# Will this change to a Trainium2 kernel pass its check?

The kernel runs 4 model parts in a row (aimv2, gmlpb, mamba370, rnnt) on the 8 cores of one Trainium2 chip. It is written with Tile and Bass and kept as a source tree under src/, which a build step joins into one file. The check builds it, runs it in the instruction-level simulator with the race detector on, and compares the outputs with a reference. The source before the change passes.

## The change

~~~diff
--- a/src/rnnt/mlp.py
+++ b/src/rnnt/mlp.py
@@ -17,9 +17,9 @@
         if out is xb:
             norm = layer_norm(env, banks, h[:], xb[:], [env.tile(f"r_ln_{n}") for n in ("c", "sq", "rs")], DK, D)
             next(norm)
-            bg("c", "sum3")
+            bg("y2", "half1 7")
             next(norm)
-            bg("c", "sum6")
+            bg("c", "sum4")
     for _ in norm:
         pass
     for d in range(DK):
@@ -28,6 +28,8 @@
         else:
             nc.vector.tensor_scalar(out=h[:, d, :], in0=h[:, d, :], scalar1=col("g_m", d), scalar2=col("b_m", d), op0=ALU.mult, op1=ALU.add)
     up(env, prm, h, hid, [banks.tile([128, T]) for _ in range(4)])
+    bg("y2", "rows")
+    env.outbox[2].store([lambda t: t[:, :]])
     bg("c", "rows1")
     for d in range(DK):
         ps = banks.tile([128, T])
--- a/src/rnnt/recur.py
+++ b/src/rnnt/recur.py
@@ -31,8 +31,8 @@
         old = state[:]
         if i < 9:
             bg("c", f"down{i + 1}" if i < 8 else "part_sent")
-        if i > 6:
-            bg("y2", ("half1 2", "half1 5", "rows")[i - 7])
+        if i > 7:
+            bg("y2", ("half1 2", "half1 5")[i - 8])
     use(env, LOG_EXP)
     return trail
 
--- a/src/schedule.py
+++ b/src/schedule.py
@@ -66,6 +66,5 @@
                 pass
             bg.add("y2", mamba.rest())
             rnnt.recur()
-            env.outbox[2].store([lambda t: t[:, :]])
             rnnt.finish()
 
~~~

## Review

The diff moves background steps of y2 from src/rnnt/recur.py and the store of env.outbox[2] from src/schedule.py into src/rnnt/mlp.py. What order do the steps of schedule.py have around the recur and finish calls, and where is the y2 generator added?

~~~text
$ cat -n src/schedule.py | sed -n '1,72p'
1	from itertools import chain, zip_longest
2	from concourse import mybir
3	from src.aimv2 import plan as aimv2_plan
4	from src.aimv2.emit import boxes
5	from src.aimv2.stages import Aimv2
6	from src.common import consts, vectors
7	from src.common.background import Background, warm
8	from src.common.env import Env
9	from src.common.exchange import Exchange
10	from src.common.pipeline import Pipeline
11	from src.common.sends import Outbox
12	from src.common.stream import Stream
13	from src.gmlpb import plan as gmlpb_plan
14	from src.gmlpb.stages import Gmlpb
15	from src.mamba370 import plan as mamba_plan
16	from src.mamba370.stages import Mamba
17	from src.rnnt import plan as rnnt_plan
18	from src.rnnt.stages import Rnnt
19	E = mybir.EngineType
20	STAGES = "start a_norm a_qkv a_att a_oproj a_mlp a_mlp2 a_mlp3 a_down g_in g_spat g_out m_in m_mix m_out r_in r_rec r_mlp end".split()
21	REMOTE = "got_ab got_c h2_ab part_got0 part_got1 g_side_all g_got h2_c_all m_h_all m_x_rows m_got sums_c".split()
22	def run(tc, ins, outs):
23	    bufs = consts.BUFS | aimv2_plan.bufs() | gmlpb_plan.bufs() | mamba_plan.bufs() | rnnt_plan.bufs()
24	    with Env(tc, ins, outs, STAGES, bufs) as env:
25	        env.stream, env.background, env.pipeline = Stream(env), Background(), Pipeline(env)
26	        env.y0_boxes, env.outbox = boxes(env), {i: Outbox(env, f"y{i}", outs[i][:, :]) for i in (1, 2, 3)}
27	        bg = env.background
28	        env.exchange = Exchange(env, REMOTE, [o.box for o in (*env.y0_boxes.values(), *env.outbox.values())], 20)
29	        with env.exchange.open(), tc.manual_schedule(engines={E.PE, E.Activation, E.DVE, E.SP, E.Pool}):
30	            vectors.clear_rows(env, ("aimv2", "gmlpb", "mamba", "rnnt", "long_row", "short_row", "tiny_row"))
31	            env.consts = consts.Consts(env)
32	            aimv2, gmlpb, mamba, rnnt = Aimv2(env), Gmlpb(env), Mamba(env), Rnnt(env)
33	            aimv2.attend(gmlpb.prm.load_early, lambda: [layer.prm.load_small() for layer in (gmlpb, mamba, rnnt)])
34	            gmlpb.prm.gains((5, 6, 7))
35	            aimv2.cross()
36	            stores = list(gmlpb.prm.turn_pos(range(4), (4, 5, 6, 7)))
37	            for keep in stores + list(gmlpb.prm.turn_pos((4, 5), (4, 5))):
38	                keep()
39	            gmlpb.prm.vec.turn(6)
40	            for half in (1, 0):
41	                gmlpb.prm.load_in(half)
42	            aimv2.tp.load_up()
43	            bg.add("rest", aimv2.rest())
44	            early = mamba.prm.prepare(3)
45	            aimv2.feed_forward({0: lambda: next(early), 10: lambda: next(early)})
46	            gmlpb.prm.load_out()
47	            gmlpb.norm()
48	            gmlpb.project()
49	            mamba.prm.load()
50	            gmlpb.spatial(lambda: mamba.prm.fold("conv", slice(0, 512)))
51	            gmlpb.finish(lambda: mamba.prm.fold("gate", slice(512, 768)))
52	            mamba.enter(gmlpb.rows)
53	            aimv2.tp.load_down()
54	            rnnt.prm.fetch("w_in")
55	            bg("c", "silu1")
56	            mamba.scan()
57	            rnnt.prm.fetch("w_back")
58	            bg("c", "silu2")
59	            gmlpb.emit()
60	            aimv2.first_rows()
61	            bg.finish("rest")
62	            mamba.finish()
63	            rnnt.prm.fetch("w_o")
64	            stores = chain(*(box.thirds() for box in (env.y0_boxes["ab", 0], env.y0_boxes["ab", 1], env.outbox[1])))
65	            for _ in zip_longest(rnnt.prm.fetch_slowly("w_mup", "w_mdown"), stores):
66	                pass
67	            bg.add("y2", mamba.rest())
68	            rnnt.recur()
69	            env.outbox[2].store([lambda t: t[:, :]])
70	            rnnt.finish()
~~~

schedule.py line 67 adds mamba.rest() as y2, line 68 runs recur, line 69 stores outbox[2], line 70 runs rnnt.finish. What does the whole of src/rnnt/mlp.py, the first hunk's file, do before and after its background calls, and which tiles does it use?

~~~text
$ cat -n src/rnnt/mlp.py | sed -n '1,60p'
1	from src.common.arena import BF16
2	from src.common.env import ACT, ALU
3	from src.common.norms import layer_norm
4	from src.common.tokens import seq_parts
5	from src.rnnt.config import D, DK, HT, T
6	def mlp(env, prm, trail):
7	    nc, col, banks, bg = env.nc, prm.vec.col, env.banks([0, 1, 2, 3]), env.background
8	    x, xb, h, hid, y3T = (env.tile(n) for n in ("r_x", "r_xb", "r_h", "r_hid", "y3T"))
9	    flat = trail[:].rearrange("p k i j -> p k (i j)")
10	    ps = banks.tile([128, DK, T])
11	    for d in range(DK):
12	        for k in range(DK):
13	            nc.tensor.matmul(ps[:, d, :], prm.w_o[:, k, 128 * d : 128 * d + 128], flat[:, k, :], start=k == 0, stop=k == DK - 1)
14	    for out in (xb, x):
15	        for d in range(DK):
16	            nc.vector.scalar_tensor_tensor(out=out[:, d, :], in0=ps[:, d, :], scalar=col("b_o", d), in1=env.y2T[:, d, :T], op0=ALU.add, op1=ALU.add)
17	        if out is xb:
18	            norm = layer_norm(env, banks, h[:], xb[:], [env.tile(f"r_ln_{n}") for n in ("c", "sq", "rs")], DK, D)
19	            next(norm)
20	            bg("c", "sum3")
21	            next(norm)
22	            bg("c", "sum6")
23	    for _ in norm:
24	        pass
25	    for d in range(DK):
26	        if d % 2:
27	            nc.scalar.activation(out=h[:, d, :], in_=h[:, d, :], func=ACT.Identity, scale=col("g_m", d), bias=col("b_m", d))
28	        else:
29	            nc.vector.tensor_scalar(out=h[:, d, :], in0=h[:, d, :], scalar1=col("g_m", d), scalar2=col("b_m", d), op0=ALU.mult, op1=ALU.add)
30	    up(env, prm, h, hid, [banks.tile([128, T]) for _ in range(4)])
31	    bg("c", "rows1")
32	    for d in range(DK):
33	        ps = banks.tile([128, T])
34	        for k in range(HT):
35	            nc.tensor.matmul(ps[:], prm.w_mdown[:, k, 128 * d : 128 * d + 128], hid[:, k, :], start=k == 0, stop=k == HT - 1)
36	        nc.vector.scalar_tensor_tensor(out=y3T[:, d, :], in0=ps[:], scalar=col("b_mdown", d), in1=x[:, d, :], op0=ALU.add, op1=ALU.add)
37	    return y3T
38	def up(env, prm, h, hid, tiles):
39	    nc, col = env.nc, prm.vec.col
40	    def product(m):
41	        def run(ps):
42	            for k in range(DK):
43	                ins = nc.tensor.matmul(ps[:], prm.w_mup[:, k, 128 * m : 128 * m + 128], h[:, k, :], start=k == 0, stop=k == DK - 1)
44	            return ins
45	        return run
46	    def copy(m):
47	        if m % 2:
48	            return lambda eng, ps: eng.activation(out=hid[:, m, :], in_=ps[:], func=ACT.Relu, bias=col("b_mup", m))
49	        return lambda eng, ps: eng.tensor_scalar(out=hid[:, m, :], in0=ps[:], scalar1=col("b_mup", m), scalar2=0.0, op0=ALU.add, op1=ALU.max)
50	    env.pipeline.run("mup", tiles, [(("dve", "act")[m % 2], product(m), copy(m)) for m in range(HT)], [h, hid, prm.w_mup, prm.vec.cols])
51	def emit(env, y3T, aside):
52	    nc, ps, y = env.nc, env.bank(0, [T, DK, 128], BF16), env.tile("y3")
53	    for d in range(DK):
54	        nc.tensor.transpose(out=ps[:, d, :], in_=y3T[:, d, :], identity=env.consts.ident[:])
55	    nc.vector.tensor_copy(out=y[:], in_=ps[:].rearrange("p k d -> p (k d)"))
56	    parts = seq_parts(y)
57	    env.outbox[3].send(parts, own=False)
58	    env.outbox[3].store([], parts)
59	    aside()
60	    env.outbox[3].store([lambda t: t[:, :].rearrange("(i s) d -> i s d", s=48)[:, 6:, :]])
~~~

schedule.py line 67 binds the label y2 to mamba.rest(), and the diff names the marks half1 2, half1 5, half1 7 and rows. Where are the rest generator, those marks and the users of y2 and c defined?

~~~text
$ grep -rnE 'def rest|half\{|"rows"|yield |bg\(|bg\.|background' src
src/aimv2/stages.py:1:from src.aimv2.attention import in_background, pipelined
src/aimv2/stages.py:50:        env.background.add("c", in_background(env, self.qkv, self.mix["c"], (8, 9)))
src/aimv2/stages.py:51:        env.background.add("c", self.rest_of_c())
src/aimv2/stages.py:57:    def rest(self):
src/aimv2/stages.py:59:        yield from self.mlp.project(1, (4, 5))
src/aimv2/stages.py:62:        yield "rows"
src/aimv2/stages.py:63:    def rest_of_c(self):
src/aimv2/stages.py:66:        yield "sent"
src/aimv2/stages.py:70:            yield f"oproj{len(ps)}"
src/aimv2/stages.py:71:        x2, h2 = yield from normed_aside(env, ps, self.xT["c"], self.vec, 6)
src/aimv2/stages.py:72:        yield from self.tp.run(x2, h2)
src/aimv2/stages.py:75:            yield f"rows{half}"
src/aimv2/norm_in.py:4:from src.common.background import warm
src/aimv2/mlp.py:14:    yield f"{name}a"
src/aimv2/mlp.py:16:    yield name
src/aimv2/mlp.py:44:                env.background("c", C_STEPS[m])
src/aimv2/mlp.py:51:        env.background("c", "x2")
src/aimv2/mlp.py:52:        env.background("rest", "products2")
src/aimv2/mlp.py:61:            yield f"products{m}"
src/aimv2/mlp.py:70:        yield "swap"
src/aimv2/mlp.py:72:        yield "sum"
src/aimv2/mlp_tp.py:21:        yield "h2_sent"
src/aimv2/mlp_tp.py:29:                        yield f"up{4 * m + 2 * j + k // 4 + 1}"
src/aimv2/mlp_tp.py:30:            yield from silu_times(env, hid[:n, m, :], env.tile("act_c")[:n], *(p[:n].rearrange("p r c -> p (r c)") for p in ps), name=f"silu{m}")
src/aimv2/mlp_tp.py:37:            yield f"down{d + 1}"
src/aimv2/mlp_tp.py:40:        yield "part_sent"
src/aimv2/mlp_tp.py:44:            yield f"sum{r + 1}"
src/aimv2/mlp_tp.py:46:        yield "y0"
src/aimv2/attention.py:69:        yield n, n and blocks[n - 1].sent
src/aimv2/attention.py:72:    yield n + 1, b.sent
src/aimv2/attention.py:73:def in_background(env, qkv, mix, tiles):
src/aimv2/attention.py:78:        yield f"scores{i}"
src/aimv2/attention.py:80:        yield f"exp{i}"
src/aimv2/attention.py:82:        yield f"turn{i}"
src/aimv2/attention.py:86:        yield f"values{i}"
src/aimv2/attention.py:89:        yield f"head{i}"
src/aimv2/oproj.py:13:        yield ps
src/aimv2/oproj.py:40:    yield "x2"
src/aimv2/oproj.py:44:    yield "total"
src/aimv2/oproj.py:46:    yield "rs"
(72 lines in all)
~~~

The grep cut at 40 lines before reaching any mamba370 line, so the marks of y2 remain unseen; mlp_tp.py lines 37 to 46 gives c marks down, part_sent, sum and y0. Where in src/mamba370/out.py are the yields, and the banks, tiles and outbox uses?

~~~text
$ grep -rnE 'def |yield|bank|tile\(|outbox' src/mamba370/out.py
9:    def __init__(self, env, prm, got, x):
10:        self.env, self.prm, self.x, self.y2T = env, prm, x, env.tile("y2T")
11:        sq, self.rs = env.tile("m_sq"), env.tile("m_rs_o")
12:        flat, self.scaled = got[:].rearrange("p r c n -> p (r c) n"), env.tile("m_scaled")
16:        rms_scale(env, env.bank(0, [128, A])[:], sq[:], self.rs[:], flat, KT, INNER)
17:    def half(self, j):
18:        nc, ps, y = self.env.nc, self.env.bank(1 if j == 0 else 7, [128, DK, A]), self.env.tile("m_y")
24:                    yield f"half{j} {2 * d + k // 8}"
29:def emit(env, y2T):
30:    nc, ps, y = env.nc, env.bank(7, [A, OUT // 128, 128], BF16), env.tile("y2")
34:    env.outbox[2].send(seq_parts(y))
~~~

out.py line 24 yields half{j} marks, line 18 puts half 1 on bank 7, line 30 puts emit on bank 7 and line 34 sends outbox[2]. Which instructions lie between the yields, and which tiles do they read and write on which engines?

~~~text
$ cat -n src/mamba370/out.py | sed -n '1,40p'
1	from src.common.arena import BF16
2	from src.common.env import ALU
3	from src.common.norms import rms_scale
4	from src.common.tables import LOG_EXP, use
5	from src.common.tokens import A, seq_parts
6	from src.mamba370.config import DK, INNER, OUT
7	KT = INNER // 128
8	class OutProj:
9	    def __init__(self, env, prm, got, x):
10	        self.env, self.prm, self.x, self.y2T = env, prm, x, env.tile("y2T")
11	        sq, self.rs = env.tile("m_sq"), env.tile("m_rs_o")
12	        flat, self.scaled = got[:].rearrange("p r c n -> p (r c) n"), env.tile("m_scaled")
13	        use(env, LOG_EXP)
14	        gains = prm.vec.cols[:, prm.vec.base["g_o"] : prm.vec.base["g_o"] + KT]
15	        env.nc.vector.tensor_tensor(out=self.scaled[:], in0=flat, in1=gains.unsqueeze(2).to_broadcast([128, KT, A]), op=ALU.mult)
16	        rms_scale(env, env.bank(0, [128, A])[:], sq[:], self.rs[:], flat, KT, INNER)
17	    def half(self, j):
18	        nc, ps, y = self.env.nc, self.env.bank(1 if j == 0 else 7, [128, DK, A]), self.env.tile("m_y")
19	        for d in range(DK):
20	            at = 128 * (DK * j + d)
21	            for k in range(KT):
22	                nc.tensor.matmul(ps[:, d, :], self.prm.w_o[k][:, at : at + 128], self.scaled[:, k, :], start=k == 0, stop=k == KT - 1)
23	                if k % 8 == 7:
24	                    yield f"half{j} {2 * d + k // 8}"
25	        ins = nc.vector.tensor_tensor(out=y[:], in0=ps[:], in1=self.rs[:].unsqueeze(1).to_broadcast([128, DK, A]), op=ALU.mult)
26	        if j == 0:
27	            self.env.stream.hold(ins)
28	        nc.vector.tensor_tensor(out=self.y2T[:, DK * j : DK * j + DK, :], in0=y[:], in1=self.x[:], op=ALU.add)
29	def emit(env, y2T):
30	    nc, ps, y = env.nc, env.bank(7, [A, OUT // 128, 128], BF16), env.tile("y2")
31	    for d in range(OUT // 128):
32	        nc.tensor.transpose(out=ps[:, d, :], in_=y2T[:, d, :], identity=env.consts.ident[:])
33	    nc.scalar.copy(out=y[:], in_=ps[:].rearrange("p k d -> p (k d)"))
34	    env.outbox[2].send(seq_parts(y))
~~~

The tiles y2, m_y, m_scaled and m_rs_o come from out.py lines 11 to 30, and r_ln_c, r_hid, y3T from mlp.py. In which stages does the mamba370 plan place the m_ ones?

~~~text
$ grep -rnE . src/mamba370/plan.py
1:from src.common import vectors
2:from src.common.arena import BF16, F32, Buf
3:from src.mamba370.config import DK, MYH, OUT, PACK, T, TAPS, TILES, VAL, W_O, WIDTH
4:def bufs():
5:    sp = {f"m_sp{i}": Buf([128, TILES, MYH], F32, "m_in", "m_in") for i in range(2)}
6:    return sp | vectors.bufs("mamba", 40, "a_norm", "a_oproj", "r_rec") | {
7:        "m_raw": Buf([128, 2, DK, WIDTH], BF16, "g_in", "g_out"),
8:        "m_raw_dt": Buf([128, 2, DK, MYH], BF16, "a_norm", "m_in"),
9:        "m_low_dt": Buf([128, DK, MYH], F32, "a_oproj", "a_mlp2", 2),
10:        "m_low": Buf([128, 512], F32, "g_spat", "g_out", 2),
11:        "m_w_conv": Buf([128, DK, 512], BF16, "g_spat", "m_in"),
12:        "m_w_gate": Buf([128, DK, 256], BF16, "g_spat", "m_in"),
13:        "m_w_dt": Buf([128, DK, MYH], BF16, "a_oproj", "m_in"),
14:        "m_diag": Buf([128, 4, TAPS, 128], BF16, "a_oproj", "m_in"),
15:        "m_heads": Buf([128, 3, MYH], F32, "a_oproj", "m_mix"),
16:        "tiny_row": Buf([128, 3 * MYH], BF16, "start", "m_in"),
17:        "m_skip": Buf([128, 2, 128], BF16, "a_oproj", "m_mix"),
18:        "m_w_o0": Buf([128, W_O[0], OUT], BF16, "m_in", "r_rec"),
19:        "m_w_o1": Buf([128, W_O[1], OUT], BF16, "m_in", "r_rec"),
20:        "m_h_sq": Buf([128, DK, 64], BF16, "m_in", "m_in"),
21:        "m_rs": Buf([128, 64], F32, "m_in", "m_in"),
22:        "m_h": Buf([128, DK, 64], BF16, "m_in", "m_in"),
23:        "m_h_all": Buf([128, 8, DK, 64], BF16, "start", "m_in"),
24:        "m_x_rows": Buf([64, 512], BF16, "start", "m_out"),
25:        "m_u": Buf([128, 4, 3 + T], BF16, "m_in", "m_mix"),
26:        "m_gate": Buf([128, 2, T], BF16, "m_in", "m_mix"),
27:        "m_dt": Buf([128, TILES, MYH], F32, "m_in", "m_mix"),
28:        "m_da": Buf([128, TILES, MYH], BF16, "m_in", "m_mix"),
29:        "m_run_r": Buf([128, TILES, MYH], F32, "m_in", "m_mix"),
30:        "m_cb": Buf([128, PACK], BF16, "m_in", "m_mix"),
31:        "m_vdt": Buf([128, TILES, VAL], BF16, "m_in", "m_mix"),
32:        "m_after": Buf([128, MYH, TILES, 128], BF16, "m_in", "m_mix"),
33:        "m_fade": Buf([128, PACK], BF16, "m_mix", "m_mix", 3),
34:        "m_send": Buf([128, 8, 2, 64], BF16, "m_mix", "m_out"),
35:        "m_got": Buf([128, 8, 2, 64], BF16, "start", "r_rec"),
36:        "m_scaled": Buf([128, 16, 64], BF16, "m_out", "r_rec"),
37:        "m_sq": Buf([128, 16, 64], BF16, "m_out", "m_out"),
38:        "m_rs_o": Buf([128, 64], F32, "m_out", "r_rec"),
39:        "m_x": Buf([128, DK, 64], BF16, "m_mix", "r_rec"),
40:        "m_y": Buf([128, 4, 64], F32, "m_out", "r_rec", 2),
(43 lines in all)
~~~

mlp.py line 8 takes r_x, r_xb, r_h, r_hid and y3T by name from the environment. With which stage spans does the rnnt plan, imported at schedule.py line 17, place them?

~~~text
$ cat -n src/rnnt/plan.py | sed -n '1,60p'
1	from src.common import vectors
2	from src.common.arena import BF16, F32, Buf
3	from src.rnnt.config import D, DK, HID, HT, SEQS, STEPS, T
4	def bufs():
5	    b = vectors.bufs("rnnt", 32, "a_norm", "r_in", "end")
6	    for key, k, n, born, dies in (("w_in", DK, 1536, "m_in", "r_in"), ("w_back", DK, 1536, "m_mix", "r_rec"), ("w_o", DK, D, "m_out", "end"), ("w_mup", DK, HID, "m_out", "end"), ("w_mdown", HT, D, "m_out", "end")):
7	        b[f"r_{key}"] = Buf([128, k, n], BF16, born, dies)
8	    for key in ("state", "r", "z", "n", "d"):
9	        b[f"r_{key}"] = Buf([128, DK, SEQS], F32, "r_rec", "r_rec", 2)
10	    for gate in "rz":
11	        b[f"r_drive_{gate}"] = Buf([128, 2, STEPS, DK, SEQS], BF16, "r_in", "r_rec")
12	    return b | {
13	        "r_h0": Buf([SEQS, D], BF16, "a_norm", "r_in"),
14	        "r_h0T": Buf([128, DK, SEQS], BF16, "r_in", "r_rec"),
15	        "r_trail": Buf([128, DK, STEPS, SEQS], BF16, "r_rec", "end"),
16	        "r_x": Buf([128, DK, T], F32, "r_mlp", "end"),
17	        "r_xb": Buf([128, DK, T], BF16, "r_mlp", "r_mlp"),
18	        "r_h": Buf([128, DK, T], BF16, "r_mlp", "r_mlp"),
19	        "r_hid": Buf([128, HT, T], BF16, "r_mlp", "end"),
20	        "r_ln_c": Buf([128, DK, T], BF16, "r_mlp", "r_mlp"),
21	        "r_ln_sq": Buf([128, DK, T], BF16, "r_mlp", "r_mlp"),
22	        "r_ln_rs": Buf([128, T], F32, "r_mlp", "r_mlp"),
23	        "y3T": Buf([128, DK, T], BF16, "r_mlp", "end"),
24	        "y3": Buf([T, D], BF16, "r_mlp", "end"),
25	    }
~~~

Out.py lines 22 to 28 read w_o, m_scaled, m_rs_o, m_x and write m_y; mamba370/plan.py lines 18, 19, 36, 38, 39 and 40 end them at r_rec, while rnnt/plan.py lines 16 to 24 start r_x to y3 at r_mlp. How does src/common/arena.py, imported there, use the spans?

~~~text
$ cat -n src/common/arena.py | sed -n '1,80p'
1	from dataclasses import dataclass
2	from math import prod
3	from concourse import mybir
4	BF16, F32 = mybir.dt.bfloat16, mybir.dt.float32
5	LIMIT, BANK = 208 * 1024, 2048
6	@dataclass
7	class Buf:
8	    shape: list
9	    dtype: object
10	    born: str
11	    dies: str
12	    slots: int = 1
13	    @property
14	    def bytes(self):
15	        size = prod(self.shape[1:]) * (2 if self.dtype == BF16 else 4)
16	        return (size + 31) // 32 * 32 * self.slots
17	def first_fit(bufs, stages, key):
18	    at, done = {}, []
19	    for name, b in sorted(bufs.items(), key=key):
20	        lo, hi = stages.index(b.born), stages.index(b.dies)
21	        assert lo <= hi, name
22	        off = 0
23	        for o, size, l, h in sorted(done):
24	            if l <= hi and lo <= h and o < off + b.bytes and off < o + size:
25	                off = o + size
26	        at[name] = off
27	        done.append((off, b.bytes, lo, hi))
28	    return max(o + s for o, s, _, _ in done), at
29	def place(bufs, stages):
30	    span = lambda b: stages.index(b.dies) - stages.index(b.born) + 1
31	    keys = [lambda kv: (-kv[1].bytes, kv[0]), lambda kv: (-kv[1].bytes * span(kv[1]), kv[0]), lambda kv: (-span(kv[1]), -kv[1].bytes, kv[0])]
32	    keys += [lambda kv: (kv[1].bytes < 4096, -span(kv[1]), -kv[1].bytes, kv[0]), lambda kv: (kv[1].bytes < 8192, stages.index(kv[1].born), -kv[1].bytes, kv[0])]
33	    keys += [lambda kv, e=e: (-kv[1].bytes * span(kv[1]) ** e, kv[0]) for e in (0.25, 0.5, 0.75, 1.5, 2.0)]
34	    keys += [lambda kv, b=b: (kv[1].bytes < b, stages.index(kv[1].born), -kv[1].bytes, kv[0]) for b in (2048, 4096, 11000, 16000)]
35	    keys += [lambda kv, b=b: (kv[1].bytes < b, stages.index(kv[1].dies), -kv[1].bytes, kv[0]) for b in (2048, 4096, 8192, 11000, 16000)]
36	    top, at = min((first_fit(bufs, stages, k) for k in keys), key=lambda r: r[0])
37	    assert top <= LIMIT, f"SBUF plan needs {top} of {LIMIT} bytes"
38	    return at
39	class Arena:
40	    def __init__(self, env, stages, bufs):
41	        self.bufs, self.at, self.count = bufs, place(bufs, stages), {}
42	        self.sbuf, self.psum = env.pool("arena"), env.psum_pool("banks")
43	    def tile(self, name, shape=None):
44	        b, n = self.bufs[name], self.count.get(name, 0)
45	        self.count[name] = n + 1
46	        off = self.at[name] + b.bytes // b.slots * (n % b.slots)
47	        return self.sbuf.tile(list(shape or b.shape), b.dtype, offset=off, name=f"{name}_{n}")
48	    def bank(self, i, shape, dtype=F32):
49	        n = self.count[i] = self.count.get(i, 0) + 1
50	        return self.psum.tile(list(shape), dtype, offset=BANK * i, name=f"bank{i}_{n}")
51	class Banks:
52	    def __init__(self, arena, banks):
53	        self.arena, self.banks, self.n = arena, list(banks), 0
54	    def tile(self, shape, dtype=F32):
55	        self.n += 1
56	        return self.arena.bank(self.banks[(self.n - 1) % len(self.banks)], shape, dtype)
~~~

Where does src/common/env.py, which mlp.py calls through env.tile and env.banks, allocate the tile and free another?

~~~text
$ cat -n src/common/env.py | sed -n '1,80p'
1	from contextlib import ExitStack
2	from concourse import mybir
3	from src.common.arena import Arena, Banks
4	ALU, ACT, AX = mybir.AluOpType, mybir.ActivationFunctionType, mybir.AxisListType
5	class Env:
6	    def __init__(self, tc, ins, outs, stages, bufs):
7	        self.tc, self.nc, self.ins, self.outs = tc, tc.nc, ins, outs
8	        self.stack, self.plan = ExitStack(), (stages, bufs)
9	    def __enter__(self):
10	        self.arena = Arena(self, *self.plan)
11	        self.tile, self.bank = self.arena.tile, self.arena.bank
12	        return self
13	    def load_pid(self):
14	        self.pid = self.nc.sync.partition_id()
15	    def __exit__(self, *exc):
16	        return self.stack.__exit__(*exc)
17	    def pool(self, name):
18	        return self.stack.enter_context(self.tc.sbuf_pool(name=name, bufs=1))
19	    def psum_pool(self, name):
20	        return self.stack.enter_context(self.tc.psum_pool(name=name, bufs=1))
21	    def banks(self, banks):
22	        return Banks(self.arena, banks)
~~~

arena.py lines 23 to 26 keep apart spans that meet, and lines 43 to 47 allocate in one pool at a fixed offset with no explicit release; r_mlp tiles may thus share bytes with tiles ending at r_rec. What does the library do on an overlapping offset, and with an access to the older tile?

~~~text
$ grep -rnE 'overlap|released|after release|use.after' docs
(library or docs, not printed)
~~~

The grep pointed to line 48 of docs/trainium-docs/programming-models/02-tile.md: tiles with offsets may overlap and the first write waits on earlier tiles, but the line was cut. What does it say of an older tile read or written after a newer tile has been written on its bytes?

~~~text
$ cat -n docs/trainium-docs/programming-models/02-tile.md | sed -n '46,54p'
(library or docs, not printed)
~~~

Which lines of src/mamba370 hold the rest generator of schedule.py line 67, the rows mark, and the spans of y2T and y2 at the end of its plan?

~~~text
$ grep -rnE '"y2T?"|"y2|def rest|"rows"|yield from|half\(|w_o|W_O ?=|^DK|^T =|, DK|y2T' src/mamba370
src/mamba370/params.py:5:from src.mamba370.config import COLS, DK, E, INNER, MYH, TAPS, VAL, W_O, WIDTH
src/mamba370/params.py:8:        self.env, self.ins, self.w_o, self.w = env, env.ins, [], {}
src/mamba370/params.py:30:        w, src, k0 = self.env.tile(f"m_w_o{part}"), self.ins["mamba370_w_o"].rearrange("(k p) d -> p k d", p=128), len(self.w_o)
src/mamba370/params.py:32:        self.w_o += [w[:, k, :] for k in range(W_O[part])]
src/mamba370/params.py:53:        nc, parts, shape = self.env.nc, [self.env.tile("m_low_dt") for _ in range(2)], [128, DK, MYH]
src/mamba370/stages.py:49:        for _ in self.out.half(0):
src/mamba370/stages.py:51:        self.env.y2T = self.out.y2T
src/mamba370/stages.py:52:    def rest(self):
src/mamba370/stages.py:53:        yield from self.out.half(1)
src/mamba370/stages.py:54:        emit(self.env, self.env.y2T)
src/mamba370/stages.py:55:        yield "rows"
src/mamba370/config.py:1:T, D, DK = 512, 512, 4
src/mamba370/config.py:8:W_O = (8, 8)
src/mamba370/norm_in.py:4:from src.mamba370.config import D, DK
src/mamba370/norm_in.py:7:    rms_scale(env, env.bank(1, [128, A])[:], sq[:], rs[:], y1T, DK, D)
src/mamba370/norm_in.py:8:    return h, env.nc.vector.tensor_tensor(out=h[:], in0=y1T, in1=rs[:].unsqueeze(1).to_broadcast([128, DK, A]), op=ALU.mult)
src/mamba370/spread.py:19:    nc, x, ps = env.nc, env.tile("m_x"), env.bank(bank, [128, DK, A], BF16)
src/mamba370/plan.py:7:        "m_raw": Buf([128, 2, DK, WIDTH], BF16, "g_in", "g_out"),
src/mamba370/plan.py:8:        "m_raw_dt": Buf([128, 2, DK, MYH], BF16, "a_norm", "m_in"),
src/mamba370/plan.py:9:        "m_low_dt": Buf([128, DK, MYH], F32, "a_oproj", "a_mlp2", 2),
src/mamba370/plan.py:11:        "m_w_conv": Buf([128, DK, 512], BF16, "g_spat", "m_in"),
src/mamba370/plan.py:12:        "m_w_gate": Buf([128, DK, 256], BF16, "g_spat", "m_in"),
src/mamba370/plan.py:13:        "m_w_dt": Buf([128, DK, MYH], BF16, "a_oproj", "m_in"),
src/mamba370/plan.py:18:        "m_w_o0": Buf([128, W_O[0], OUT], BF16, "m_in", "r_rec"),
src/mamba370/plan.py:19:        "m_w_o1": Buf([128, W_O[1], OUT], BF16, "m_in", "r_rec"),
src/mamba370/plan.py:20:        "m_h_sq": Buf([128, DK, 64], BF16, "m_in", "m_in"),
src/mamba370/plan.py:22:        "m_h": Buf([128, DK, 64], BF16, "m_in", "m_in"),
src/mamba370/plan.py:23:        "m_h_all": Buf([128, 8, DK, 64], BF16, "start", "m_in"),
src/mamba370/plan.py:39:        "m_x": Buf([128, DK, 64], BF16, "m_mix", "r_rec"),
src/mamba370/plan.py:41:        "y2T": Buf([128, OUT // 128, 64], BF16, "m_out", "end"),
src/mamba370/plan.py:42:        "y2": Buf([64, OUT], BF16, "r_rec", "end"),
src/mamba370/out.py:10:        self.env, self.prm, self.x, self.y2T = env, prm, x, env.tile("y2T")
src/mamba370/out.py:17:    def half(self, j):
src/mamba370/out.py:18:        nc, ps, y = self.env.nc, self.env.bank(1 if j == 0 else 7, [128, DK, A]), self.env.tile("m_y")
src/mamba370/out.py:22:                nc.tensor.matmul(ps[:, d, :], self.prm.w_o[k][:, at : at + 128], self.scaled[:, k, :], start=k == 0, stop=k == KT - 1)
src/mamba370/out.py:25:        ins = nc.vector.tensor_tensor(out=y[:], in0=ps[:], in1=self.rs[:].unsqueeze(1).to_broadcast([128, DK, A]), op=ALU.mult)
src/mamba370/out.py:28:        nc.vector.tensor_tensor(out=self.y2T[:, DK * j : DK * j + DK, :], in0=y[:], in1=self.x[:], op=ALU.add)
src/mamba370/out.py:29:def emit(env, y2T):
src/mamba370/out.py:30:    nc, ps, y = env.nc, env.bank(7, [A, OUT // 128, 128], BF16), env.tile("y2")
src/mamba370/out.py:32:        nc.tensor.transpose(out=ps[:, d, :], in_=y2T[:, d, :], identity=env.consts.ident[:])
~~~

By the documentation a first write on shared bytes waits for the last use of the tiles written there earlier, and mamba370/stages.py lines 53 to 55 keep half 1 and emit before the mark rows. mlp.py line 16 writes r_xb before the new y2 step, whose matmul reads m_w_o0, m_w_o1 and m_scaled. The computed offsets are open. Does the check stop on a cycle?

## Verdict

1. The change moves the end of y2 from recur into mlp: matmuls after half1 5 up to half1 7 now follow the first layer_norm step, and out.py lines 25 to 34 follow up().
2. Before, m_w_o0, m_w_o1, m_scaled, m_rs_o, m_x and m_y had their last use in recur, which matches their end r_rec (mamba370/plan.py lines 18, 19, 36, 38, 39, 40). r_x, r_xb, r_h, r_hid, r_ln_* and y3T start at r_mlp (rnnt/plan.py lines 16 to 23), so arena.py lines 23 to 26 let both groups share bytes.
3. Now those uses come after mlp.py line 16 wrote r_xb. The library makes a first write on shared bytes wait for the older tile's last use. If r_xb lies on m_w_o0, m_w_o1 or m_scaled, its vector write waits for a later matmul, which likely stands on the tensor engine behind layer_norm matmuls that need r_xb. Likewise a vector write of r_hid on m_rs_o or m_x would wait for out.py line 25 or 28, later on the same engine.
4. y2T and y2 live to end (lines 41, 42); mlp.py reads chunks 0 to 3 from half 0. Bank 7 is outside banks 0 to 3 of mlp; its use by c was not read and stays open.
5. The marks exist: out.py line 24 and mlp_tp.py line 44. The order of outbox[2] against the sums of c is open.
6. Shared bytes weigh most. The offsets were not computed, but overlap is likely, with a cycle of waits.

Forecast: deadlock.

## The check

~~~text
tile_stack_aimv2_gmlpb_mamba370_rnnt.py: 51 modules, 1813 lines
E   concourse.bass_interp.DeadlockException: Deadlock detected!
E   Tile r_xb_0_5287 (needed by I-5308, InstTensorScalarPtr from src/rnnt/mlp.py:16) is waiting for a slot of tag 'offset=5824 bytes=480 bufs=1 align_bytes=32' of pool 'arena' (bufs=1); live tiles on the bytes of that tag's free slots: m_w_o0_0_2778.
E   If tiles on the same bytes must be live at the same time, give one of them other bytes, for example with offset= or a larger ring window.
Core 0 deadlocked waiting for tile slot r_xb_0_5287 (space=SB, bytes=61440, tag=Some("offset=5824 bytes=480 bufs=1 align_bytes=32_arena_95")) in I-5308
(cores stuck: [0]; every core's waits and its program are in check.log)
1 failed
~~~

## Finding the cause

The build stopped on r_xb waiting for the bytes of m_w_o0, which the review had named as the case that weighs most. Which buffers of the whole tree are born at r_rec or r_mlp or end there?

~~~text
$ grep -rnE '"r_rec"|"r_mlp"' src
src/aimv2/plan.py:26:        "w_guC": Buf([128, 2, DK, 352], BF16, "a_mlp3", "r_mlp"),
src/aimv2/plan.py:28:        "h2_c_all": Buf([128, 8, DK, 64], BF16, "start", "r_mlp"),
src/mamba370/plan.py:6:    return sp | vectors.bufs("mamba", 40, "a_norm", "a_oproj", "r_rec") | {
src/mamba370/plan.py:18:        "m_w_o0": Buf([128, W_O[0], OUT], BF16, "m_in", "r_rec"),
src/mamba370/plan.py:19:        "m_w_o1": Buf([128, W_O[1], OUT], BF16, "m_in", "r_rec"),
src/mamba370/plan.py:35:        "m_got": Buf([128, 8, 2, 64], BF16, "start", "r_rec"),
src/mamba370/plan.py:36:        "m_scaled": Buf([128, 16, 64], BF16, "m_out", "r_rec"),
src/mamba370/plan.py:38:        "m_rs_o": Buf([128, 64], F32, "m_out", "r_rec"),
src/mamba370/plan.py:39:        "m_x": Buf([128, DK, 64], BF16, "m_mix", "r_rec"),
src/mamba370/plan.py:40:        "m_y": Buf([128, 4, 64], F32, "m_out", "r_rec", 2),
src/mamba370/plan.py:42:        "y2": Buf([64, OUT], BF16, "r_rec", "end"),
src/rnnt/plan.py:6:    for key, k, n, born, dies in (("w_in", DK, 1536, "m_in", "r_in"), ("w_back", DK, 1536, "m_mix", "r_rec"), ("w_o", DK, D, "m_out", "end"), ("w_mup", DK, HID, "m_out", "end"), ("w_mdown", HT, D, "m_out", "end")):
src/rnnt/plan.py:9:        b[f"r_{key}"] = Buf([128, DK, SEQS], F32, "r_rec", "r_rec", 2)
src/rnnt/plan.py:11:        b[f"r_drive_{gate}"] = Buf([128, 2, STEPS, DK, SEQS], BF16, "r_in", "r_rec")
src/rnnt/plan.py:14:        "r_h0T": Buf([128, DK, SEQS], BF16, "r_in", "r_rec"),
src/rnnt/plan.py:15:        "r_trail": Buf([128, DK, STEPS, SEQS], BF16, "r_rec", "end"),
src/rnnt/plan.py:16:        "r_x": Buf([128, DK, T], F32, "r_mlp", "end"),
src/rnnt/plan.py:17:        "r_xb": Buf([128, DK, T], BF16, "r_mlp", "r_mlp"),
src/rnnt/plan.py:18:        "r_h": Buf([128, DK, T], BF16, "r_mlp", "r_mlp"),
src/rnnt/plan.py:19:        "r_hid": Buf([128, HT, T], BF16, "r_mlp", "end"),
src/rnnt/plan.py:20:        "r_ln_c": Buf([128, DK, T], BF16, "r_mlp", "r_mlp"),
src/rnnt/plan.py:21:        "r_ln_sq": Buf([128, DK, T], BF16, "r_mlp", "r_mlp"),
src/rnnt/plan.py:22:        "r_ln_rs": Buf([128, T], F32, "r_mlp", "r_mlp"),
src/rnnt/plan.py:23:        "y3T": Buf([128, DK, T], BF16, "r_mlp", "end"),
src/rnnt/plan.py:24:        "y3": Buf([T, D], BF16, "r_mlp", "end"),
~~~

The verdict left bank 7 open, where out.py lines 18 and 30 place the sums of half 1 and the turned rows. Which lines of src take banks by number?

~~~text
$ grep -rnE '\bbanks?\(' src
src/aimv2/norm_in.py:12:        self.env, self.qkv, self.banks, self.ps = env, qkv, env.banks([0, 1, 6, 7]), {}
src/aimv2/norm_in.py:72:    ps = env.bank(bank, [128, DK, rows], BF16)
src/aimv2/mlp.py:33:        env, nc, banks = self.env, self.env.nc, self.env.banks([0, 1, 2])
src/aimv2/mlp.py:57:        accs = [env.bank(b, [128, 2, 2, N]) for b in banks]
src/aimv2/mlp_tp.py:24:            ps = [env.bank(b, [128, CORES, C]) for b in ((4, 5) if m else (6, 7))]
src/aimv2/mlp_tp.py:31:        banks, part = env.banks([4, 5]), env.tile("part_c")
src/aimv2/mlp_tp.py:41:        ps = env.bank(4, [128, DK, C])
src/aimv2/attention.py:16:        self.s, st = env.bank(self.s_bank, [128, 1536]), env.tile("att_s")
src/aimv2/attention.py:26:        nc, self.ps = self.env.nc, [self.env.bank(b, [128, 8, 128], BF16) for b in self.t_banks]
src/aimv2/qkv.py:8:        self.banks = env.banks([2, 3, 4, 5])
src/aimv2/qkv.py:29:        nc, ps = self.env.nc, self.env.bank(bank, [128, 4, E])
src/aimv2/qkv.py:47:        self.banks = self.env.banks([7, 6])
src/aimv2/emit.py:7:    ps, y = env.bank(bank, [n, 4, 128], BF16), env.tile(f"y0_{part}{half}")
src/aimv2/oproj.py:8:        ps = env.bank(banks[j], [128, HALF, n])
src/aimv2/oproj.py:23:    total = env.bank(bank, [128, n])
src/aimv2/oproj.py:41:    total = env.bank(bank, [128, n])
src/common/arena.py:48:    def bank(self, i, shape, dtype=F32):
src/common/arena.py:56:        return self.arena.bank(self.banks[(self.n - 1) % len(self.banks)], shape, dtype)
src/common/rows.py:5:    ps = env.bank(bank, [p, n])
src/common/vectors.py:21:        ps = self.env.bank(bank, [128, 128], BF16)
src/common/env.py:21:    def banks(self, banks):
src/common/background.py:23:    ps = env.bank(bank, [128, 512])
src/gmlpb/params.py:29:            ps = env.bank(bank, [128, T], BF16)
src/gmlpb/stages.py:16:        for step, _ in enumerate(layer_norm(env, env.banks([0, 1]), h[:], env.y0T[:, :DK, :], tmp, DK, D)):
src/gmlpb/project.py:9:        ps, cut = env.bank(j, [N, 512]), slice(512 * j, 512 * j + 512)
src/gmlpb/project.py:31:    tiles = [env.bank(b, [P, N]) for b in banks]
src/gmlpb/out.py:5:    nc, y1T, prod, ps = env.nc, env.tile("y1T"), env.tile("g_prod"), env.bank(0, [128, DK, N])
src/gmlpb/out.py:16:    nc, y1, ps = env.nc, env.tile("y1"), env.bank(bank, [N, DK, 128], BF16)
src/gmlpb/spatial.py:17:            ps, cut = env.bank(2 * h + j, [m, CORES, n]), slice(s0, s0 + CORES * n)
src/mamba370/stages.py:35:        p.banks = env.banks([0, 1])
src/mamba370/mix.py:15:            ps, n = self.env.bank(6 + b % 2, [128, T]), T - 128 * b
src/mamba370/mix.py:24:            ps = self.env.bank(b % 2, [128, 2, 128], BF16)
src/mamba370/mix.py:48:        accs = [env.bank(c, [128, T]) for c in range(2)]
src/mamba370/norm_in.py:7:    rms_scale(env, env.bank(1, [128, A])[:], sq[:], rs[:], y1T, DK, D)
src/mamba370/spread.py:19:    nc, x, ps = env.nc, env.tile("m_x"), env.bank(bank, [128, DK, A], BF16)
src/mamba370/decay.py:10:        ps = self.env.bank(0, [128, TILES, MYH])
src/mamba370/decay.py:22:        near, far = (self.env.bank(b, [128, n]) for b, n in zip(banks, (T, rest)))
src/mamba370/project.py:7:        self.env, self.prm, self.h, self.banks = env, prm, h_all, env.banks([1, 2, 3])
src/mamba370/project.py:11:        nc, ps = self.env.nc, self.env.bank(0, [128, TILES, MYH])
src/mamba370/conv.py:5:    nc, ps = env.nc, env.bank(6 + c % 2, [128, T])
(48 lines in all)
~~~

The marks sum3, sum4, sum6 and rows1 of c belong to src/aimv2/mlp_tp.py line 44 and src/aimv2/stages.py line 75. Which tiles and banks do these steps use?

~~~text
$ cat -n src/aimv2/mlp_tp.py | sed -n '15,60p'
15	        for m, (h0, n) in enumerate(TP_TILES):
16	            env.stream.load(self.w_dn[:n, m, :], env.ins["aimv2_w_down"][bass.ds(env.pid * TP + h0, n), :])
17	    def run(self, x2, h2):
18	        env, nc = self.env, self.env.nc
19	        all_h2, sums = (env.exchange.tiles[n] for n in ("h2_c_all", "sums_c"))
20	        env.exchange.broadcast(all_h2[:], h2[:], repeat="R p k n -> S p R k n")
21	        yield "h2_sent"
22	        hid = env.tile("hid_c")
23	        for m, (h0, n) in enumerate(TP_TILES):
24	            ps = [env.bank(b, [128, CORES, C]) for b in ((4, 5) if m else (6, 7))]
25	            for j in range(2):
26	                for k in range(DK):
27	                    nc.tensor.matmul(ps[j][:n], self.w[:, j, k, h0 : h0 + n], all_h2[:, :, k, :], start=k == 0, stop=k == DK - 1)
28	                    if k % 4 == 3:
29	                        yield f"up{4 * m + 2 * j + k // 4 + 1}"
30	            yield from silu_times(env, hid[:n, m, :], env.tile("act_c")[:n], *(p[:n].rearrange("p r c -> p (r c)") for p in ps), name=f"silu{m}")
31	        banks, part = env.banks([4, 5]), env.tile("part_c")
32	        for d in range(DK):
33	            ps = banks.tile([128, CORES, C])
34	            for m, (_, n) in enumerate(TP_TILES):
35	                nc.tensor.matmul(ps[:], self.w_dn[:n, m, 128 * d : 128 * d + 128], hid[:n, m, :], start=m == 0, stop=m == 2)
36	            nc.scalar.copy(out=part[:, :, d, :], in_=ps[:])
37	            yield f"down{d + 1}"
38	        self.y0T = env.tile("y0T_c")
39	        env.exchange.broadcast(sums[:], part[:], rearrange="R p S d n -> S p R d n")
40	        yield "part_sent"
41	        ps = env.bank(4, [128, DK, C])
42	        for r in range(CORES):
43	            nc.tensor.matmul(ps[:], env.consts.ident[:], sums[:, r], start=r == 0, stop=r == CORES - 1)
44	            yield f"sum{r + 1}"
45	        nc.vector.tensor_tensor(out=self.y0T[:], in0=ps[:], in1=x2[:], op=ALU.add)
46	        yield "y0"
~~~

The c generator ends in rest_of_c of src/aimv2/stages.py, lines 63 to 75 by the first grep. Which bank do its rows steps use, and what follows the mark sent?

~~~text
$ cat -n src/aimv2/stages.py | sed -n '55,80p'
55	    def first_rows(self):
56	        self.env.y0_rows = rows(self.env, "ab", self.env.y0T, 0, 3)
57	    def rest(self):
58	        env = self.env
59	        yield from self.mlp.project(1, (4, 5))
60	        send(env, "ab", env.y0_rows, 0)
61	        send(env, "ab", rows(env, "ab", env.y0T, 1, 7), 1)
62	        yield "rows"
63	    def rest_of_c(self):
64	        env, got = self.env, self.env.exchange.tiles["got_c"]
65	        env.exchange.broadcast(got[:], self.mix["c"][:], rearrange="R p S k -> S p R k")
66	        yield "sent"
67	        ps = []
68	        for half in products(env, "c", self.w_o, got, (6, 7)):
69	            ps.append(half)
70	            yield f"oproj{len(ps)}"
71	        x2, h2 = yield from normed_aside(env, ps, self.xT["c"], self.vec, 6)
72	        yield from self.tp.run(x2, h2)
73	        for half in range(2):
74	            send(env, "c", rows(env, "c", self.tp.y0T, half, 5), half)
75	            yield f"rows{half}"
76	        store_c(env)
~~~

The listings showed the tiles born at r_mlp in rnnt/plan.py lines 16 to 24, and c on banks 4 and 5 in mlp_tp.py lines 31 and 41 and stages.py line 74; bank 7 in recur stays unread. Does a life up to r_mlp for the operands of half 1 cure the cycle?

The build names r_xb, written by mlp.py line 16, waiting for bytes still held by m_w_o0. mamba370/plan.py line 18 ends m_w_o0 at r_rec and rnnt/plan.py line 17 starts r_xb at r_mlp, so arena.py lines 23 to 26 placed both on shared bytes. The change moved the steps after half1 5 from recur into mlp.py, after that write: the matmuls of out.py line 22 up to half1 7 still read m_w_o0. The write waits for them, while they are issued only after it and after the first layer_norm step. m_w_o1, m_scaled, m_rs_o, m_x and m_y are now used in mlp too, out.py lines 22 to 28, with the same end r_rec.

~~~diff
--- a/src/mamba370/plan.py
+++ b/src/mamba370/plan.py
@@ -15,8 +15,8 @@
         "m_heads": Buf([128, 3, MYH], F32, "a_oproj", "m_mix"),
         "tiny_row": Buf([128, 3 * MYH], BF16, "start", "m_in"),
         "m_skip": Buf([128, 2, 128], BF16, "a_oproj", "m_mix"),
-        "m_w_o0": Buf([128, W_O[0], OUT], BF16, "m_in", "r_rec"),
-        "m_w_o1": Buf([128, W_O[1], OUT], BF16, "m_in", "r_rec"),
+        "m_w_o0": Buf([128, W_O[0], OUT], BF16, "m_in", "r_mlp"),
+        "m_w_o1": Buf([128, W_O[1], OUT], BF16, "m_in", "r_mlp"),
         "m_h_sq": Buf([128, DK, 64], BF16, "m_in", "m_in"),
         "m_rs": Buf([128, 64], F32, "m_in", "m_in"),
         "m_h": Buf([128, DK, 64], BF16, "m_in", "m_in"),
@@ -33,11 +33,11 @@
         "m_fade": Buf([128, PACK], BF16, "m_mix", "m_mix", 3),
         "m_send": Buf([128, 8, 2, 64], BF16, "m_mix", "m_out"),
         "m_got": Buf([128, 8, 2, 64], BF16, "start", "r_rec"),
-        "m_scaled": Buf([128, 16, 64], BF16, "m_out", "r_rec"),
+        "m_scaled": Buf([128, 16, 64], BF16, "m_out", "r_mlp"),
         "m_sq": Buf([128, 16, 64], BF16, "m_out", "m_out"),
-        "m_rs_o": Buf([128, 64], F32, "m_out", "r_rec"),
-        "m_x": Buf([128, DK, 64], BF16, "m_mix", "r_rec"),
-        "m_y": Buf([128, 4, 64], F32, "m_out", "r_rec", 2),
+        "m_rs_o": Buf([128, 64], F32, "m_out", "r_mlp"),
+        "m_x": Buf([128, DK, 64], BF16, "m_mix", "r_mlp"),
+        "m_y": Buf([128, 4, 64], F32, "m_out", "r_mlp", 2),
         "y2T": Buf([128, OUT // 128, 64], BF16, "m_out", "end"),
         "y2": Buf([64, OUT], BF16, "r_rec", "end"),
     }
~~~

The plan likely fits below the limit. The tiles of mlp then lie apart from the operands of half 1, the cycle of slots should be gone, and the kernel likely passes with the moved steps in place.

~~~text
tile_stack_aimv2_gmlpb_mamba370_rnnt.py: 51 modules, 1813 lines
Relative error of output 0 in the simulator: 3.546e-03
Relative error of output 1 in the simulator: 5.654e-03
Relative error of output 2 in the simulator: 7.376e-03
Relative error of output 3 in the simulator: 8.683e-03
1 passed
~~~

The fix was run again with one part left out at a time (lines of the changed kernel):
- src/mamba370/plan.py:18: needed; without it: E   concourse.bass_interp.DeadlockException: Deadlock detected!
- src/mamba370/plan.py:36: not needed, the check passes without it.
- src/mamba370/plan.py:38: not needed, the check passes without it.

What is left of the fix, which passes:

~~~diff
--- a/src/mamba370/plan.py
+++ b/src/mamba370/plan.py
@@ -15,8 +15,8 @@
         "m_heads": Buf([128, 3, MYH], F32, "a_oproj", "m_mix"),
         "tiny_row": Buf([128, 3 * MYH], BF16, "start", "m_in"),
         "m_skip": Buf([128, 2, 128], BF16, "a_oproj", "m_mix"),
-        "m_w_o0": Buf([128, W_O[0], OUT], BF16, "m_in", "r_rec"),
-        "m_w_o1": Buf([128, W_O[1], OUT], BF16, "m_in", "r_rec"),
+        "m_w_o0": Buf([128, W_O[0], OUT], BF16, "m_in", "r_mlp"),
+        "m_w_o1": Buf([128, W_O[1], OUT], BF16, "m_in", "r_mlp"),
         "m_h_sq": Buf([128, DK, 64], BF16, "m_in", "m_in"),
         "m_rs": Buf([128, 64], F32, "m_in", "m_in"),
         "m_h": Buf([128, DK, 64], BF16, "m_in", "m_in"),
~~~

## Why

The change moved the y2 steps after half1 5 from recur into src/rnnt/mlp.py. Their matmuls, src/mamba370/out.py line 22, read m_w_o0 and m_w_o1, planned to end at r_rec, while r_xb starts at r_mlp. The build stopped with r_xb, needed by mlp.py line 16, waiting for bytes on which m_w_o0 was live; that write stands before the moved matmuls. With only the ends of m_w_o0 and m_w_o1 set to r_mlp the check passed; without that edit it deadlocked. The two were changed together, so the runs do not separate them.

In these runs, the kernel failed where m_w_o0 and m_w_o1 were read after the first write of r_xb though planned to end at r_rec, and passed where their planned lives covered their last reads.

Read before the verdict: src/schedule.py:1-72, src/rnnt/mlp.py:1-60, src/mamba370/out.py:1-40, src/rnnt/plan.py:1-60, src/common/arena.py:1-80, src/common/env.py:1-80, docs/trainium-docs/programming-models/02-tile.md:46-54.
